# Will this change to a Trainium2 kernel pass its check?

The kernel runs 3 model parts in a row (pe, gru, lumina) on the 8 cores of one Trainium2 chip. It is written with Tile and Bass and kept as a source tree under src/, which a build step joins into one file. The check builds it, runs it in the instruction-level simulator with the race detector on, and compares the outputs with a reference. The source before the change passes.

## The change

~~~diff
--- a/src/pe/attention.py
+++ b/src/pe/attention.py
@@ -4,7 +4,7 @@
 PIECES = ((0, 512), (512, 768))
 BANKS_MAX, BANKS_SCORE, BANKS_OUT, BANKS_EARLY = banks.of("max")[::2], banks.of("score"), banks.of("out"), banks.of("tile")
 JOBS = [(j, h) for j in range(len(CHUNKS)) for h in range(2)]
-LEAD = 1
+SPARE = 9
 EARLY = 2
 LATER = (1, 3)
 class State:
@@ -12,11 +12,14 @@
         self.max_ring, self.score_ring = softmax.Pass(BANKS_MAX), softmax.Pass(BANKS_SCORE)
         self.early_ring = softmax.Pass(BANKS_EARLY)
         self.rows, self.scored, self.weighed, self.inverse, self.divided = {}, {}, {}, {}, {}
-        self.first, self.maxes = [], []
+        self.first, self.maxes, row = [], [], None
         for i, job in enumerate(JOBS):
             first, second, finish = max_units(k, self, job, self.early_ring if i < EARLY else self.max_ring)
-            (self.first if i < EARLY else self.maxes).extend(first)
-            self.maxes += [*second, finish]
+            self.first += first if i < EARLY else []
+            units = second if i < EARLY else first + second
+            self.maxes += [units[0], *([row] if row else []), *units[1:]]
+            row = finish
+        self.maxes.append(row)
     def early(self, k, count):
         for _ in range(count):
             self.first.pop(0)()
@@ -25,14 +28,15 @@
     j, h = job
     _, _, t0, n, _, _ = CHUNKS[j]
     tiles = n // P
+    m, marks = sb.pe_m1[:, h, 0:tiles], []
     def unit(t, i):
         k0, width = PIECES[i]
         softmax.max_unit(k, (ring, s.max_ring)[i], sb.pe_qa[:, h, t0 + t * P : t0 + (t + 1) * P], sb.pe_ka[:, h], k0, width, sb.pe_m2[:, h, t, i : i + 1])
+        if (t, i) == (tiles - 1, 1):
+            k.dve.after(*s.max_ring.read[s.max_ring.count - 1])
+            marks.append(k.dve.mark(nc.vector.reduce_max(out=m, in_=sb.pe_m2[:, h, 0:tiles], axis=AXIS.X)))
     def finish():
-        m = sb.pe_m1[:, h, 0:tiles]
-        k.dve.after(*s.max_ring.read[s.max_ring.count - 1])
-        mark = k.dve.mark(nc.vector.reduce_max(out=m, in_=sb.pe_m2[:, h, 0:tiles], axis=AXIS.X))
-        s.rows[job] = softmax.max_rows(k, m, mark, tiles, s.max_ring, sb.pe_qa[64:65, h, t0 : t0 + n], k.dve)
+        s.rows[job] = softmax.max_rows(k, m, marks[0], tiles, s.max_ring, sb.pe_qa[64:65, h, t0 : t0 + n], k.dve)
     return [lambda t=t: unit(t, 0) for t in range(tiles)], [lambda t=t: unit(t, 1) for t in range(tiles)], finish
 def units_of(job):
     tiles = 512 // CHUNKS[job[0]][3]
@@ -92,16 +96,17 @@
     for call in p.beside:
         maxes.pop(0)()
         call()
-    for _ in range(LEAD):
-        maxes.pop(0)()
+    beside = len(maxes)
     for i in range(len(units) + 2 + LATER[-1]):
         if i < len(units):
             score(k, s, *units[i])
-        if maxes:
+        if i in p.late:
+            p.late[i]()
+        while maxes and len(maxes) > beside - (i + 1) * beside / (len(units) - SPARE):
             maxes.pop(0)()
         if 2 <= i < len(units) + 2:
             job, t, tiles = units[i - 2]
-            k.pe.after(k.dve, p.values[min((t + tiles - 1) // 4, 2)])
+            k.pe.after(k.dve, p.values[2])
             value(k, s, job, t, tiles)
             if t + tiles == TILES:
                 later[i + LATER[0]] = lambda job=job: invert(k, s, job)
--- a/src/pe/first.py
+++ b/src/pe/first.py
@@ -125,16 +125,19 @@
     s.early(k, 1)
     f.value_product(1, 0, 1)
     s.early(k, 2)
+    f.value_product(1, 2, 3)
+    f.values(1)
     p = f.p
     k.norms, p.tables = f.n, f.tables[2]
-    def last():
-        k.pe.after(k.act, k.act.n)
-        f.angled(2, 0)
-        f.summed(2, 0, bank=project.BANK_SPARE)
-        f.values(1)
+    def value_product():
         f.value_product(2, 0, 1)
         p.last = f.marks[2]
-        f.values(2)
-    p.beside = (lambda: None, lambda: f.value_product(1, 2, 3), lambda: None, lambda: None, last)
+    def queries():
+        f.angled(2, 0)
+        k.pe.after(k.pool, k.cols)
+        f.summed(2, 0, bank=project.BANK_SPARE)
+    none = lambda: None
+    p.beside = (none, none, none, value_product, none, lambda: f.values(2))
+    p.late = {0: queries}
     return p, s
 
~~~

## Review

The diff alters the order of max units, moves value products and the last angled step, replaces the wait on k.act.n by one on k.cols, and makes each value wait for p.values[2]. The open question is how begin and the run loop order max units, scores and values.

~~~text
$ cat -n src/pe/attention.py | sed -n '76,140p'
76	def begin(k, p, n):
77	    for which in range(2):
78	        p.turns[0, which].hold(k.pe)
79	    k.pe.after(k.pool, p.blank)
80	    k.pe.after(k.act, n.copied[TILES - 1])
81	    return State(k)
82	def run(k, p, s):
83	    for i in (1, 2):
84	        p.turns[i, 1].hold(k.pe)
85	    for which in range(2):
86	        k.pe.after(k.act, p.raw[2, which])
87	    k.pe.after(*s.early_ring.read[s.early_ring.count - 1])
88	    tables.use(k, tables.ATTENTION)
89	    maxes = s.maxes
90	    units = [unit for job in JOBS for unit in units_of(job)]
91	    later = {}
92	    for call in p.beside:
93	        maxes.pop(0)()
94	        call()
95	    for _ in range(LEAD):
96	        maxes.pop(0)()
97	    for i in range(len(units) + 2 + LATER[-1]):
98	        if i < len(units):
99	            score(k, s, *units[i])
100	        if maxes:
101	            maxes.pop(0)()
102	        if 2 <= i < len(units) + 2:
103	            job, t, tiles = units[i - 2]
104	            k.pe.after(k.dve, p.values[min((t + tiles - 1) // 4, 2)])
105	            value(k, s, job, t, tiles)
106	            if t + tiles == TILES:
107	                later[i + LATER[0]] = lambda job=job: invert(k, s, job)
108	                later[i + LATER[1]] = lambda job=job: divide(k, s, job)
109	        if i in later:
110	            later[i]()
111	    return s
~~~

The diff also edits src/pe/first.py near line 125. This look asks what the class f does in value_product, values, angled and summed.

~~~text
$ cat -n src/pe/first.py | sed -n '1,80p'
1	from src.common import banks, rope
2	from src.common.warm import warm
3	from src.pe import attention, norm, project
4	from src.pe.config import CHUNKS, TILES, by_block
5	IDLE = {0: 10, 1: 3, 2: 3, 3: 3}
6	def blank(k, i):
7	    sb, j, h = k.sb, i // 2 % 2, i % 2
8	    cols = slice(640 * j, 640 * j + 640)
9	    part, value = ((sb.pe_qa[64:128, h, cols], 0.0), (sb.pe_ka[64:128, h, cols], 1.0), (sb.pe_va[:, 5 * h : 5 * h + 5, 64:192], 1.0))[i // 4]
10	    k.pool.after(k.pool, k.pool.n)
11	    return k.pool.chain(k.nc.gpsimd.memset(part, value))
12	class First:
13	    def __init__(self, k, loads):
14	        self.k, self.loads, self.n, self.p = k, loads, norm.Norm(), project.Chunks()
15	        self.angles, self.fold, self.marks, self.tables = rope.Tables(k.sb.pe_angx, project.BANK_SPARE), project.Fold(), {}, {}
16	    def stats(self, *tiles):
17	        for t in tiles:
18	            norm.stats(self.k, self.n, t, self.loads.x[t])
19	            norm.rows(self.k, self.n, t)
20	            if t <= 5:
21	                self.blank(t + 2)
22	    def blank(self, *parts):
23	        for i in parts:
24	            self.p.blank = blank(self.k, i)
25	    def scale(self, t):
26	        norm.scale(self.k, self.n, t)
27	    def turn(self, t):
28	        norm.turn(self.k, self.n, t, banks.of("tile"), project.BANK_SPARE, IDLE.get(t, 0))
29	    def bias(self):
30	        project.fold_bias(self.k, self.fold, self.loads.qkv, self.loads.early)
31	    def gain(self):
32	        project.fold_gain(self.k, self.fold, self.loads.early)
33	    def ready(self, i):
34	        self.k.pe.after(self.k.act, self.fold.bias)
35	        self.k.pe.after(self.k.act, self.n.copied[min(4 * i + 3, TILES - 1)])
36	        self.k.pe.after(self.k.dve, self.fold.scaled)
37	    def product(self, i, which):
38	        project.product(self.k, self.p, i, CHUNKS[i], which)
39	    def value_product(self, i, *tiles):
40	        self.marks[i] = project.value_product(self.k, self.p, i, CHUNKS[i], tiles)
41	    def values(self, i):
42	        project.values(self.k, self.p, i, CHUNKS[i], self.marks[i], self.fold.bias)
43	    def spread(self, i, *parts):
44	        sb, c = self.k.sb, CHUNKS[i]
45	        self.loads.angles.done(self.k.pool)
46	        jobs = [(sb.pe_angn[:, a, c[0] : c[0] + c[1]], by_block(out, c)) for a, out in enumerate((sb.pe_cosT, sb.pe_sinT))]
47	        self.make = self.angles.spread(self.k, jobs, parts)
48	    def table(self, i):
49	        self.tables[i] = self.make()
50	    def angled(self, i, which):
51	        project.angled(self.k, self.p, i, CHUNKS[i], self.tables[i], which)
52	    def summed(self, i, which, line=None, bank=None):
53	        project.summed(self.k, self.p, i, CHUNKS[i], which, line or self.k.act, bank)
54	def run(k, loads):
55	    f = First(k, loads)
56	    loads.consts.done(k.pe)
57	    f.blank(0, 1)
58	    f.stats(0, 1)
59	    f.scale(0)
60	    f.turn(0)
61	    f.stats(2)
62	    f.scale(1)
63	    f.turn(1)
64	    f.stats(3)
65	    f.bias()
66	    f.scale(2)
67	    f.turn(2)
68	    f.stats(4)
69	    f.scale(3)
70	    f.gain()
71	    f.turn(3)
72	    f.scale(4)
73	    f.stats(5)
74	    f.spread(0, 0, 1)
75	    f.stats(6)
76	    f.spread(0, 2, 3)
77	    warm(k, project.BANK_SPARE, 3)
78	    f.ready(0)
79	    f.product(0, 1)
80	    f.turn(4)
~~~

The second part of src/pe/first.py holds the code that the diff edits. This look asks what order the calls have around lines 80 to 143 before the change.

~~~text
$ cat -n src/pe/first.py | sed -n '80,145p'
80	    f.turn(4)
81	    f.product(0, 0)
82	    f.scale(5)
83	    f.turn(5)
84	    f.table(0)
85	    f.stats(7)
86	    f.spread(1, 0, 1)
87	    f.scale(6)
88	    f.turn(6)
89	    f.value_product(0, 0, 1)
90	    f.stats(8)
91	    f.spread(1, 2, 3)
92	    f.scale(7)
93	    f.turn(7)
94	    f.value_product(0, 2, 3)
95	    f.angled(0, 1)
96	    f.angled(0, 0)
97	    f.stats(9)
98	    f.scale(8)
99	    f.summed(0, 1)
100	    f.summed(0, 0, k.dve)
101	    f.table(1)
102	    f.spread(2, 0, 1, 2, 3)
103	    f.blank(8, 9)
104	    f.ready(1)
105	    f.product(1, 1)
106	    f.turn(8)
107	    f.scale(9)
108	    f.turn(9)
109	    f.angled(1, 1)
110	    f.product(1, 0)
111	    s = attention.begin(k, f.p, f.n)
112	    s.early(k, 2)
113	    f.summed(1, 1)
114	    f.table(2)
115	    f.ready(2)
116	    f.product(2, 1)
117	    f.angled(1, 0)
118	    s.early(k, 2)
119	    f.values(0)
120	    f.summed(1, 0)
121	    f.product(2, 0)
122	    f.angled(2, 1)
123	    s.early(k, 1)
124	    f.summed(2, 1)
125	    s.early(k, 1)
126	    f.value_product(1, 0, 1)
127	    s.early(k, 2)
128	    p = f.p
129	    k.norms, p.tables = f.n, f.tables[2]
130	    def last():
131	        k.pe.after(k.act, k.act.n)
132	        f.angled(2, 0)
133	        f.summed(2, 0, bank=project.BANK_SPARE)
134	        f.values(1)
135	        f.value_product(2, 0, 1)
136	        p.last = f.marks[2]
137	        f.values(2)
138	    p.beside = (lambda: None, lambda: f.value_product(1, 2, 3), lambda: None, lambda: None, last)
139	    return p, s
~~~

Lines 111-139 of src/pe/first.py show last() runs angled, summed, values(1), value_product(2) in one go as the fifth beside call. The calls value_product, values, angled and summed go to src/pe/project.py, and their waits are not yet seen. This look asks which banks, marks and waits each of them has.

~~~text
$ cat -n src/pe/project.py | sed -n '1,80p'
1	from src.common import banks, rope
2	from src.common.names import ACT, ALU, P
3	from src.pe.config import KC
4	BANK_Q, BANK_K, BANKS_TURN, BANK_V, BANK_SPARE = (banks.of(n) for n in ("q", "k", "pair", "v", "spare"))
5	class Fold:
6	    scaled = bias = 0
7	def fold_bias(k, f, weights, early):
8	    nc, sb = k.nc, k.sb
9	    weights.done(k.pe)
10	    early.done(k.pe)
11	    ps, pv = sb.bank(BANK_Q), sb.bank(BANK_K)[:, 0:P]
12	    for i in range(2):
13	        for c in range(KC):
14	            nc.tensor.matmul(ps[:, i : i + 1], lhsT=sb.w_qkv[:, i, c], rhs=sb.v_ba[:, c : c + 1], start=(c == 0), stop=False)
15	        inst = nc.tensor.matmul(ps[:, i : i + 1], lhsT=sb.v_bqkv[:, i], rhs=sb.k_ones[0:1, 0:1], start=False, stop=True)
16	    qk = k.pe.mark(inst)
17	    for c in range(KC):
18	        nc.tensor.matmul(pv, lhsT=sb.v_ba[:, c : c + 1].broadcast_to([P, P]), rhs=sb.w_qkv[:, 2, c], start=(c == 0), stop=False)
19	    f.qk, f.v = qk, k.pe.mark(nc.tensor.matmul(pv, lhsT=sb.k_ones[0:1, :], rhs=sb.v_bqkv[:, 2], start=False, stop=True))
20	    k.act.after(k.pe, f.v)
21	    f.bias = k.act.mark(nc.scalar.copy(sb.pe_cvb[:, :], pv))
22	def fold_gain(k, f, early):
23	    nc, sb, ps = k.nc, k.sb, k.sb.bank(BANK_Q)
24	    early.done(k.dve)
25	    gains = k.dve.mark(nc.vector.tensor_copy(sb.v_gaf[:, :], sb.v_ga[:, :]))
26	    k.dve.after(k.pe, f.qk)
27	    nc.vector.tensor_copy(sb.v_cqk[:, :], ps[:, 0:2])
28	    k.dve.after(k.pe, f.v)
29	    k.dve.after(k.dve, gains)
30	    for c in range(KC):
31	        inst = nc.vector.tensor_scalar_mul(sb.w_qkv[:, :, c], sb.w_qkv[:, :, c], sb.v_gaf[:, c : c + 1])
32	    f.scaled = k.dve.mark(inst)
33	class Chunks:
34	    def __init__(self):
35	        self.raw, self.angled, self.turns, self.values = {}, {}, {}, {}
36	def product(k, s, i, chunk, which):
37	    nc, sb = k.nc, k.sb
38	    _, _, t0, n, _, _ = chunk
39	    ps = sb.bank((BANK_Q, BANK_K)[which])[:, 0:n]
40	    k.pe.after(k.act, s.raw.get((i - 1, which)))
41	    for c in range(KC):
42	        inst = nc.tensor.matmul(ps, lhsT=sb.w_qkv[:, which, c], rhs=sb.pe_hT[:, c, t0 : t0 + n], start=(c == 0), stop=(c == KC - 1))
43	    k.act.after(k.pe, k.pe.mark(inst))
44	    k.act.after(k.dve, s.angled.get((i - 2, which)))
45	    s.raw[i, which] = k.act.mark(nc.scalar.activation(out=sb.pe_qb[:, i % 2, which, 0:n], in_=ps, func=ACT.Identity, bias=sb.v_cqk[:, which : which + 1], scale=1.0))
46	def value_product(k, s, i, chunk, tiles):
47	    nc, sb = k.nc, k.sb
48	    _, _, t0, n, _, _ = chunk
49	    ps = sb.bank(BANK_V)[:, 0:n]
50	    k.pe.after(k.dve, s.values.get(i - 1))
51	    for t in tiles:
52	        for c in range(KC):
53	            at = t0 + t * P
54	            inst = nc.tensor.matmul(ps[:, t * P : (t + 1) * P], lhsT=sb.pe_hT[:, c, at : at + P], rhs=sb.w_qkv[:, 2, c], start=(c == 0), stop=(c == KC - 1))
55	    return k.pe.mark(inst)
56	def angled(k, s, i, chunk, tables, which):
57	    sb = k.sb
58	    _, _, t0, n, _, _ = chunk
59	    cols, before = slice(t0, t0 + n), s.turns.get((i - 1, which))
60	    k.dve.after(k.act, tables)
61	    s.angled[i, which] = rope.products(
62	        k, sb.pe_qb[:, i % 2, which, 0:n], (k.act, s.raw[i, which]), sb.pe_cosT[:, cols], sb.pe_sinT[:, cols],
63	        sb.pe_t1[:, which, 0:n], sb.pe_t2[:, which, 0:n], before.turned if before else None,
64	    )
65	def summed(k, s, i, chunk, which, line, bank=None):
66	    sb = k.sb
67	    _, _, t0, n, _, _ = chunk
68	    cols, dst, before = slice(t0, t0 + n), (sb.pe_qa, sb.pe_ka)[which], s.turns.get((i - 1, which))
69	    if before:
70	        before.hold(k.pe)
71	    outs = [(slice(0, 64), dst[0:64, 0, cols], line), (slice(64, 128), dst[0:64, 1, cols], line)]
72	    bank = BANKS_TURN[which] if bank is None else bank
73	    s.turns[i, which] = rope.add(k, s.angled[i, which], bank, n, sb.pe_t1[:, which, 0:n], sb.pe_t2[:, which, 0:n], outs)
74	def values(k, s, i, chunk, mark, bias):
75	    nc, sb = k.nc, k.sb
76	    _, _, t0, n, _, _ = chunk
77	    ps = sb.bank(BANK_V)[:, 0:n].rearrange("p (t f) -> p t f", f=P)
78	    a, tiles = t0 // P, n // P
79	    k.dve.after(k.pe, mark)
80	    k.dve.after(k.act, bias)
~~~

The rings take banks by name from src/common/banks.py, which has not been read. This look asks which bank numbers the names max, score, out, tile and the rest hold.

~~~text
$ cat -n src/common/banks.py | sed -n '1,60p'
1	from src.common.stages import STAGES
2	ROWS = (
3	    ("tile", (0, 1), "start", "qkv", ()),
4	    ("q", (2,), "start", "qkv", ()),
5	    ("k", (3,), "start", "qkv", ()),
6	    ("pair", (4, 5), "start", "qkv", ()),
7	    ("v", (6,), "start", "qkv", ()),
8	    ("spare", (7,), "start", "qkv", ()),
9	    ("max", (0, 1, 2, 3), "qkv", "att", ("tile", "q", "k")),
10	    ("score", (4, 5), "att", "att", ()),
11	    ("out", (6, 7), "att", "att", ()),
12	    ("own", (2, 3), "wo", "wo", ()),
13	    ("wo", (0, 1, 2, 3), "wo", "wo", ("own",)),
14	    ("norm", (4, 5), "wo", "wo", ()),
15	    ("mod", (7,), "wo", "up", ()),
16	    ("warm_wo", (6,), "wo", "wo", ()),
17	    ("up", (0, 1, 2, 3, 6, 7, 4, 5), "up", "up", ("mod",)),
18	    ("down", (0, 1, 2, 3), "down", "down", ()),
19	    ("rows0", (4, 7), "gru_out", "gru_out", ()),
20	    ("gate_rx", (0, 1), "gru", "gru", ()),
21	    ("gate_z", (2, 3), "gru", "gru", ()),
22	    ("gate_h", (4,), "gru", "gru", ()),
23	    ("state", (5, 6), "down", "gru", ()),
24	    ("warm_gru", (7,), "gru", "gru", ()),
25	    ("shift", (7, 3), "gru", "gru", ("gate_z", "warm_gru")),
26	    ("angles", (1,), "gru", "gru", ("gate_rx",)),
27	    ("late", (1, 3), "gru", "gru_out", ("gate_rx", "gate_z", "shift", "angles")),
28	    ("norm_x", (0, 2), "gru_out", "l_in", ()),
29	    ("rows1_late", (5,), "gru_out", "l_in", ()),
30	    ("warm_in", (3,), "l_in", "l_in", ()),
31	    ("pack", (0, 1, 2), "l_qkv", "l_qkv", ()),
32	    ("mean", (3, 4, 5), "l_qkv", "l_qkv", ()),
33	    ("l_v", (6, 7), "l_qkv", "l_qkv", ()),
34	    ("l_score", (0, 1, 2), "l_att", "l_att", ()),
35	    ("l_max", (3, 4, 5), "l_att", "l_att", ()),
36	    ("l_out", (3, 4, 5), "l_att", "l_att", ("l_max",)),
37	    ("l_row", (6, 7), "l_att", "l_att", ()),
38	    ("warm_att", (7,), "l_att", "l_att", ("l_row",)),
39	    ("early", (7,), "l_att", "l_att", ("l_row", "warm_att")),
40	    ("part", (0, 1, 2, 6), "l_wo", "l_wo", ()),
41	    ("sum", (7, 0), "l_wo", "l_wo", ("part",)),
42	    ("rows1_early", (2,), "l_wo", "l_wo", ("part",)),
43	    ("l_norm", (3, 4), "l_wo", "l_wo", ()),
44	    ("warm_wo2", (5,), "l_wo", "l_wo", ()),
45	    ("gate", (0, 2), "l_ff", "l_ff", ()),
46	    ("gated", (1, 6), "l_ff", "l_ff", ()),
47	    ("part2", (3, 4, 5, 7), "l_down", "l_down", ()),
48	    ("sum2", (0, 6), "l_down", "l_down", ()),
49	    ("rows2", (1, 2), "l_down", "l_down", ()),
50	)
51	def checked(rows):
52	    stage, table = STAGES.index, {}
53	    for i, (name, banks, first, last, _) in enumerate(rows):
54	        for other, others, a, b, _ in rows[:i]:
55	            meet = stage(first) <= stage(b) and stage(a) <= stage(last) and set(banks) & set(others)
56	            assert not meet or other in rows[i][4], (other, name)
57	        table[name] = banks
58	    return table
59	TABLE = checked(ROWS)
60	def of(name):
~~~

The diff replaces the wait on k.act.n by one on k.cols before BANK_SPARE is written. The waits and marks come from k.pe, k.dve, k.act and k.pool objects whose class has not been read. This look asks where after, mark, chain, hold, done and k.cols are defined in src/.

~~~text
$ grep -rnE 'def (after|mark|chain|hold|done|sync|scatter|release|wait|cols)|\.cols\b|k\.norms|p\.late|p\.beside|LEAD' src
src/main.py:19:        self.up_done, self.wo_done, self.down_done, self.cols, self.mod, self.norms, self.send_free = {}, 0, 0, 0, 0, None, 0
src/pe/first.py:129:    k.norms, p.tables = f.n, f.tables[2]
src/pe/first.py:138:    p.beside = (lambda: None, lambda: f.value_product(1, 2, 3), lambda: None, lambda: None, last)
src/pe/output.py:22:    k.dve.after(k.pool, k.cols)
src/pe/layer.py:33:    k.cols = vectors.turn(k, loads.late, project.BANK_SPARE)
src/pe/layer.py:34:    silu = mod.condition(k, (k.pool, k.cols))
src/pe/attention.py:7:LEAD = 1
src/pe/attention.py:92:    for call in p.beside:
src/pe/attention.py:95:    for _ in range(LEAD):
src/common/lines.py:7:    def mark(self, inst):
src/common/lines.py:11:    def chain(self, inst):
src/common/lines.py:15:    def after(self, line, value):
src/common/lines.py:26:    def done(self, line):
src/common/stream.py:21:    def wait(self, line, key):
src/common/rope.py:32:    def hold(self, line):
src/common/exchange.py:16:    def scatter(self, key, dst, src, behind=None):
~~~

Banks: max is 0 to 3, score 4 and 5, out 6 and 7, with v in 6 and spare in 7; k.cols is set at src/pe/layer.py:33. This look asks what runs between first.run and attention.run in src/pe/layer.py.

~~~text
$ cat -n src/pe/layer.py | sed -n '1,70p'
1	from src.common import banks, consts, tables, vectors
2	from src.common.lines import Batch
3	from src.common.warm import warm
4	from src.gru import layer as gru_layer
5	from src.lumina import layer as lumina_layer
6	from src.lumina import load as lumina_load
7	from src.lumina import mod
8	from src.pe import attention, first, load, mlp, output, project
9	from src.pe.config import TILES
10	class Loads:
11	    def __init__(self, k):
12	        tc = k.tc
13	        self.early, self.late, self.consts, self.qkv = (Batch(tc, n) for n in ("early", "late", "consts", "qkv"))
14	        self.angles, self.own = Batch(tc, "angles"), Batch(tc, "own")
15	        self.x = [Batch(tc, f"x{t}") for t in range(TILES)]
16	def start(k):
17	    loads = Loads(k)
18	    load.x_and_weights(k, loads.x, loads.qkv)
19	    consts.load(k, loads.consts)
20	    tables.use(k, tables.GATES)
21	    vectors.load_early(k, loads.early)
22	    load.angles(k, loads.angles)
23	    vectors.load_late(k, loads.late)
24	    return loads
25	def run(k):
26	    nc, sb = k.nc, k.sb
27	    loads = start(k)
28	    loads.x[TILES - 1].done(k.sp)
29	    for key, out, in_ in (*load.output_weights(k), *load.up_weights(k), *load.down_weights(k)[:4]):
30	        k.stream.push(key, out, in_)
31	    projected, s = first.run(k, loads)
32	    k.pe.after(k.act, projected.tables)
33	    k.cols = vectors.turn(k, loads.late, project.BANK_SPARE)
34	    silu = mod.condition(k, (k.pool, k.cols))
35	    attention.run(k, projected, s)
36	    k.sp.after(k.pe, projected.last)
37	    k.sp.after(k.dve, projected.turns[2, 0].raw)
38	    load.own_rows(k, loads.own)
39	    for key, out, in_ in (*load.down_weights(k)[4:], *lumina_load.mod_weights(k)[:1]):
40	        k.stream.push(key, out, in_)
41	    warm(k, attention.BANKS_SCORE[1], 12)
42	    mod_loads = lumina_load.mod_weights(k)
43	    k.x.arrived(k.sp, "mix2")
44	    for (key, out, in_), free in zip(mod_loads[1:3], ((k.pe, s.weighed[2, 1, 9]), (k.dve, s.divided[2, 1]))):
45	        k.stream.push(key, out, in_, [free])
46	    x_mark = output.own_transposed(k, loads.own, (s.max_ring.read[s.max_ring.count - 1],) * 2)
47	    k.stream.push(*mod_loads[3], [(k.dve, x_mark)])
48	    def idle(i):
49	        if i == 0:
50	            k.pe.after(k.dve, s.divided[2, 1])
51	            mod.columns(k, silu, (6, 7))
52	            warm(k, banks.of("warm_wo"), 4)
53	        else:
54	            k.mod = mod.columns(k, silu, (0, 1, 2, 3, 4, 5, 8))
55	            warm(k, banks.of("warm_wo"), 4)
56	    h2 = output.run(k, x_mark, s, idle)
57	    tables.use(k, tables.GELU)
58	    act, x2_mark = mlp.up(k, h2, (mod.BANK, mod.send(k, k.mod, h2)))
59	    tables.use(k, tables.GATES)
60	    for line in (k.act, k.dve):
61	        k.x.departed(line, k.x.sent)
62	    gru_layer.prefetch(k, lumina_load.projection_weights(k))
63	    lumina_layer.prefetch_early(k)
64	    k.gains = mod.gains(k)
65	    entry = gru_layer.Entry(k, gru_layer.small_loads(k, [(k.pe, k.wo_done)]))
66	    angles = lumina_layer.Angles(k)
67	    return mlp.down(k, act, x2_mark, entry.chunk), entry, angles
~~~

The grep put hold in src/common/rope.py:32, the module of products, add and Tables. This look asks which waits they make and who reads the bank of summed and of table.

~~~text
$ cat -n src/common/rope.py | sed -n '1,75p'
1	from src.common.names import P
2	class Tables:
3	    def __init__(self, wide, bank):
4	        self.wide, self.bank, self.turned, self.copied = wide, bank, 0, 0
5	    def spread(self, k, jobs, parts=range(4)):
6	        nc, copies = k.nc, [(i, h) for i in range(len(jobs)) for h in range(2)]
7	        k.pool.after(k.pe, self.turned)
8	        for i, h in (copies[part] for part in parts):
9	            angles = jobs[i][0]
10	            n = angles.shape[1]
11	            src = angles.unsqueeze(3).broadcast_to([P, n, 32, 2])
12	            spread = k.pool.mark(nc.gpsimd.tensor_copy(self.wide[:, 4 * i : 4 * i + n, h], src))
13	        return lambda: self.turn(k, jobs, spread)
14	    def turn(self, k, jobs, spread):
15	        nc, sb = k.nc, k.sb
16	        k.pe.after(k.pool, spread)
17	        k.pe.after(k.act, self.copied)
18	        ps = sb.bank_bf(self.bank)
19	        for i, (angles, _) in enumerate(jobs):
20	            for t in range(angles.shape[1]):
21	                src = self.wide[:, 4 * i + t].rearrange("p h i two -> p (h i two)")
22	                inst = nc.tensor.transpose(ps[:, (4 * i + t) * P : (4 * i + t + 1) * P], src, sb.k_ident[:, :])
23	        self.turned = k.pe.mark(inst)
24	        k.act.after(k.pe, self.turned)
25	        for i, (angles, out) in enumerate(jobs):
26	            cols = ps[:, 4 * i * P : (4 * i + angles.shape[1]) * P]
27	            self.copied = k.act.mark(nc.scalar.copy(out, cols.rearrange("p (t c b) -> p t c b", c=8, b=16)))
28	        return self.copied
29	class Turn:
30	    def __init__(self, raw, turned, read):
31	        self.raw, self.turned, self.read = raw, turned, read
32	    def hold(self, line):
33	        for pair in self.read:
34	            line.after(*pair)
35	def products(k, raw, raw_mark, cos, sin, t1, t2, free):
36	    k.dve.after(*raw_mark)
37	    k.dve.after(k.pe, free)
38	    k.nc.vector.tensor_mul(t1, raw, cos)
39	    return k.dve.mark(k.nc.vector.tensor_mul(t2, raw, sin))
40	def add(k, mark, bank, n, t1, t2, outs):
41	    nc, sb = k.nc, k.sb
42	    ps = sb.bank(bank)[:, 0:n]
43	    k.pe.after(k.dve, mark)
44	    nc.tensor.matmul(ps, lhsT=sb.k_ident[:, :], rhs=t1, start=True, stop=False)
45	    turned = k.pe.mark(nc.tensor.matmul(ps, lhsT=sb.k_turn[:, :], rhs=t2, start=False, stop=True))
46	    read = []
47	    for rows, dst, line in outs:
48	        line.after(k.pe, turned)
49	        read.append((line, line.mark((nc.scalar.copy if line is k.act else nc.vector.tensor_copy)(dst, ps[rows]))))
50	    return Turn(mark, turned, read)
~~~

In old last(), summed precedes value_product, so p.last also covered its matmuls; the change reverses that. Line 33 of src/pe/layer.py calls vectors.turn with bank 7 and sets k.cols, a mark on the Pool line. This look asks which engine reads bank 7 in vectors.turn and what marks close that read.

~~~text
$ cat -n src/common/vectors.py | sed -n '30,80p'
30	    assert i + count <= rows
31	    return k.sb.v_cols[:, at + i : at + i + count]
32	def rows_of(ap):
33	    flat = ap[:, :].flatten() if len(ap.shape) == 2 else ap[:]
34	    return flat.rearrange("(r p) -> r p", p=P)
35	def load_early(k, batch):
36	    sb, ins, engine = k.sb, k.ins, k.nc.gpsimd
37	    batch.load(engine, sb.v_ga[:, :], ins["pe_g_a"][:].rearrange("(p c) -> p c", c=8))
38	    batch.load(engine, sb.v_ba[:, :], ins["pe_b_a"][:].rearrange("(p c) -> p c", c=8))
39	    for i, name in enumerate(("pe_b_q", "pe_b_k", "pe_b_v")):
40	        batch.load(engine, sb.v_bqkv[:, i], ins[name][:].rearrange("(r p) -> r p", r=1))
41	def load_late(k, batch):
42	    ins, engine = k.ins, k.nc.sync
43	    for name, n in LIST:
44	        batch.load(engine, k.sb.v_rows[COL[name][0] : COL[name][0] + n, :], rows_of(ins[name]))
45	    for name, a, b in HEADS:
46	        at = COL[name][0]
47	        for i, src in enumerate((a, b)):
48	            batch.load(engine, k.sb.v_rows[at : at + 1, 64 * i : 64 * i + 64], ins[src][:].rearrange("(r p) -> r p", r=1))
49	def turn(k, batch, bank):
50	    nc, sb = k.nc, k.sb
51	    n = N_ALL
52	    ps = sb.bank_bf(bank)[:, 0:n]
53	    batch.done(k.pe)
54	    k.act.after(k.pe, k.pe.mark(nc.tensor.transpose(ps, sb.v_rows[0:n, :], sb.k_ident[0:n, 0:n])))
55	    k.pool.after(k.act, k.act.mark(nc.scalar.copy(sb.v_cols[:, 0:n], ps)))
56	    nc.gpsimd.tensor_mul(sb.v_bols[:, :], col(k, "pe_b_o", 0, 8), col(k, "pe_ls_a", 0, 8))
57	    return k.pool.chain(nc.gpsimd.tensor_mul(sb.v_bdls[:, :], col(k, "pe_b_down", 0, 8), col(k, "pe_ls_m", 0, 8)))
~~~

vectors.turn's ACT copy of bank 7 precedes the Pool mark k.cols, so line 57 orders that read. Lines 36-40 of src/pe/layer.py make the SP engine wait for p.last and turns[2,0].raw before loading own rows. src/pe/load.py holds own_rows, down_weights and the rest, and no line of it is known yet. This look asks which tiles these loads write.

~~~text
$ cat -n src/pe/load.py | sed -n '1,40p'
1	from concourse import bass
2	from src.pe.config import TILES
3	from src.pe.plan import DN_HEAD
4	def x_and_weights(k, tiles, weights):
5	    names = iter(enumerate(("pe_w_q", "pe_w_k", "pe_w_v")))
6	    for t in range(TILES):
7	        tiles[t].load(k.nc.sync, k.sb.pe_x[:, t], k.ins["pe_x"][t * 128 : (t + 1) * 128, :])
8	        if t in (1, 2, 3):
9	            i, name = next(names)
10	            weights.load(k.nc.sync, k.sb.w_qkv[:, i], k.ins[name][:, :].rearrange("(p k) n -> p k n", k=8))
11	def angles(k, batch):
12	    for i, name in enumerate(("pe_cos", "pe_sin")):
13	        batch.load(k.nc.sync, k.sb.pe_angn[:, i], k.ins[name][:, :].rearrange("(t p) d -> p t d", p=128))
14	def own_rows(k, batch):
15	    nc, sb = k.nc, k.sb
16	    x = k.ins["pe_x"][:, :].rearrange("(i c b) d -> c i b d", c=8, b=16)
17	    mine = x[bass.ds(k.pid, 1)]
18	    batch.load(nc.sync, sb.pe_xo[:, 0], mine[0:1, 0:8].squeeze(0))
19	    batch.load(nc.sync, sb.pe_xo[0:32, 1], mine[0:1, 8:10].squeeze(0))
20	def output_weights(k):
21	    src = k.ins["pe_w_o"][:, :].rearrange("(k p) n -> p k n", p=128)
22	    return [(f"w_o{i}", k.sb.w_o[:, 4 * i : 4 * i + 4], src[:, 4 * i : 4 * i + 4]) for i in range(2)]
23	def up_weights(k):
24	    src = k.ins["pe_w_up"][:, :].rearrange("(k p) (g n) -> p g k n", p=128, n=512)
25	    return [(f"w_up{g}", k.sb.w_up[:, g], src[:, g]) for g in range(8)]
26	def down_weights(k):
27	    src = k.ins["pe_w_down"][:, :].rearrange("(j p) n -> p j n", p=128)
28	    head = DN_HEAD // 4
29	    out = [(f"w_dn{g}", k.sb.w_dn[:, 4 * g : 4 * g + 4], src[:, 4 * g : 4 * g + 4]) for g in range(head)]
30	    for g in range(head, 8):
31	        at = 4 * g - DN_HEAD
32	        out.append((f"w_dn{g}", k.sb.w_dn_tail[:, at : at + 4], src[:, 4 * g : 4 * g + 4]))
33	    return out
~~~

stream.push is called at lines 29-30, 40, 45 and 47 of src/pe/layer.py, some with a free list. This look asks what src/common/stream.py does with the SP queue and the stream order.

~~~text
$ cat -n src/common/stream.py | sed -n '1,40p'
1	LANES = 6
2	class Stream:
3	    def __init__(self, tc, sp):
4	        self.sp = sp
5	        self.sems = [tc.alloc_semaphore(f"stream_{i}") for i in range(LANES)]
6	        self.count = 0
7	        self.at = {}
8	    def push(self, key, out, in_, free=(), most=LANES):
9	        i, lane = self.count, self.count % LANES
10	        if i >= most:
11	            self.arrived(self.sp, i - most)
12	        for line, mark in free:
13	            self.sp.after(line, mark)
14	        self.sp.e.dma_start(out=out, in_=in_).then_inc(self.sems[lane], 16)
15	        self.at[key] = i
16	        self.count += 1
17	    def pieces(self, key, parts, free=(), most=LANES):
18	        for i, (out, in_) in enumerate(parts):
19	            self.push((key, i), out, in_, free, most)
20	        self.at[key] = self.count - 1, len(parts)
21	    def wait(self, line, key):
22	        last, count = self.at[key] if isinstance(self.at[key], tuple) else (self.at[key], 1)
23	        for i in range(max(last - count + 1, last - LANES + 1), last + 1):
24	            self.arrived(line, i)
25	    def arrived(self, line, i):
26	        lane, value = i % LANES, 16 * (i // LANES + 1)
27	        name = f"stream_{lane}"
28	        if line.seen.get(name, 0) < value:
29	            line.e.wait_ge(self.sems[lane], value)
30	            line.seen[name] = value
~~~

w_dn_tail is written by the pushes of down_weights(k)[4:]; stream.push waits for older stream loads and the free list. This look asks what W_DN and DN_HEAD are and how rows are placed.

~~~text
$ cat -n src/pe/plan.py | sed -n '1,60p'
1	from src.common.names import BF, F32, P
2	W_QKV, W_O, W_UP, W_DN, A0 = 4096, 10240, 26624, 92160, 157696
3	X_TILES = W_DN + 45056
4	DN_HEAD = 16
5	ROWS = (
6	    ("w_qkv", W_QKV, (P, 3, 8, P), BF, "start", "qkv"),
7	    ("w_o", W_O, (P, 8, 1024), BF, "start", "wo"),
8	    ("w_up", W_UP, (P, 8, 8, 512), BF, "start", "up"),
9	    ("w_dn", W_DN, (P, DN_HEAD, 1024), BF, "start", "down"),
10	    ("w_dn_tail", W_DN + DN_HEAD * 2048, (P, 32 - DN_HEAD, 1024), BF, "att", "down"),
11	    ("pe_x", X_TILES, (P, 10, 1024), BF, "start", "qkv"),
12	    ("pe_hT", A0, (P, 8, 1280), BF, "start", "qkv"),
13	    ("pe_hn", W_DN + 32768, (P, 4, 1024), BF, "start", "qkv"),
14	    ("pe_qb", A0 + 20736, (P, 2, 2, 512), BF, "start", "qkv"),
15	    ("pe_t1", A0 + 26624, (P, 2, 512), BF, "start", "qkv"),
16	    ("pe_t2", W_DN + 40960, (P, 2, 512), BF, "start", "qkv"),
17	    ("pe_cvb", A0 + 28672, (P, P), F32, "start", "qkv"),
18	    ("pe_qa", A0 + 29184, (P, 2, 1280), BF, "start", "att"),
19	    ("pe_ka", A0 + 34304, (P, 2, 1280), BF, "start", "att"),
20	    ("pe_va", A0 + 39424, (P, 10, 256), BF, "start", "att"),
21	    ("pe_cosT", A0 + 44544, (P, 1280), BF, "start", "qkv"),
22	    ("pe_sinT", A0 + 47104, (P, 1280), BF, "start", "qkv"),
23	    ("pe_mixall", A0 + 49664, (P, 8, 160), BF, "start", "wo"),
24	    ("v_bqkv", A0 + 53504, (1, 3, P), BF, "start", "qkv"),
25	    ("pe_angn", A0 + 52224, (P, 2, 10, 32), BF, "start", "qkv"),
26	    ("pe_angx", W_DN + 43008, (P, 8, 2, 32, 2), BF, "start", "qkv"),
27	    ("pe_PT0", A0, (P, 10, 512), BF, "att", "att"),
28	    ("pe_PT1", A0 + 10240, (P, 10, 512), BF, "att", "att"),
29	    ("pe_m2", A0 + 20480, (P, 2, 4, 2), F32, "att", "att"),
30	    ("pe_m1", A0 + 20608, (P, 2, 4), BF, "att", "att"),
31	    ("pe_ln", A0 + 20672, (P, 512), F32, "att", "att"),
32	    ("pe_rl", A0 + 22720, (P, 512), F32, "att", "att"),
33	    ("pe_mix", A0 + 24768, (P, 8, 160), BF, "att", "wo"),
34	    ("pe_xo", A0 + 44544, (P, 2, 1024), BF, "att", "att"),
35	    ("pe_xT", A0 + 52224, (P, 8, 160), BF, "att", "wo"),
36	    ("pe_x2", A0, (P, 8, 160), F32, "wo", "down"),
37	    ("pe_x2b", A0 + 5120, (P, 8, 160), BF, "wo", "wo"),
38	    ("pe_c", A0 + 7680, (P, 8, 160), F32, "wo", "wo"),
39	    ("pe_sq", A0 + 12800, (P, 8, 160), BF, "wo", "wo"),
40	    ("pe_h2", A0 + 15360, (P, 8, 160), BF, "wo", "up"),
41	    ("pe_rstd", A0 + 17920, (P, 2, 160), F32, "wo", "wo"),
42	    ("pe_hid", A0 + 29184, (P, 32, 160), BF, "up", "down"),
43	    ("pe_y0", A0 + 19200, (P, 8, 160), BF, "down", "l_att"),
44	    ("pe_y0n", A0 + 21760, (P, 2, 1024), BF, "down", "l_qkv"),
45	)
~~~

W_DN 92160 and DN_HEAD 16 put w_dn_tail at offset 32768 and pe_t2 at 40960 behind W_DN, so they share bytes. The pushes at lines 39-40 of src/pe/layer.py follow two SP waits at lines 36-37. A DMA by SP into w_dn_tail may now be unordered with a PE read of pe_t2.

## Verdict

1. The change moves summed(2, 0) from last() to p.late[0], after score 0, and sets p.last from value_product(2, 0, 1), now emitted earlier, in the fourth beside call.
2. Before, first.py:133-136 put summed ahead of value_product on PE, so the SP wait on p.last at layer.py:36 also covered its read of pe_t2 (rope.py:45).
3. Now p.last is older than that read. The wait at layer.py:37 covers turns[2, 0].raw, the DVE products, not the matmul. stream.py:8-14 adds waits for older loads alone, since the pushes at layer.py:39-40 give no free list.
4. plan.py:2-16 places pe_t2 at W_DN + 40960. w_dn_tail starts at 32768, and its second push (w_dn5, load.py:30-32) starts at 32768 + 4 * 2048 = 40960: the same bytes.
5. Closed: bank 7, by k.cols after the ACT copy (vectors.py:54-57) and the older wait on tables (layer.py:32); banks 4 and 5, by the turns[2, 1] hold at attention.py:83-84; bank 6, by p.values[2]. Waits name marks already emitted, so no cycle.
6. The risk that weighs most is the w_dn5 DMA write against the PE read of pe_t2; it likely fires, as a data race.

Forecast: data race.

## The check

~~~text
tile_stack_pe_gru_lumina.py: 47 modules, 2087 lines
E   concourse.bass_interp.WorkerRaceCondition: Worker process crashed during simulation: 1 (exit code 1), 2 (exit code 1), 3 (exit code 1), 4 (exit code 1), 5 (exit code 1), 6 (exit code 1), 7 (exit code 1), 8 (exit code 1)
E   Worker 1 raised bass_rust.RaceCondition: Single-core race (core 0)
E   WRITE(timed_kernel/w_dn_tail_121) without proper synchronization with prior op READ(timed_kernel/pe_t2_127) which is PE instruction #313, but this WRITE is only synchronized with PE instructions through #310. The current op is SDMA packets on HWDGE queue of SP (qSPDynamicHW) engines 0,1,2,3,4,5,6,7,8,9,10,11,12,13,14,15 (#47 on engine 0).
E   Prior Instruction I-976 :  PE Matmult out=[dt.float32@psum_banks_set+3584:[[4096, 128], [1, 256]]] in=[dt.bfloat16@timed_kernel/pe_t2_127_set:[[1024, 128], [1, 256]], dt.bfloat16@timed_kernel/k_mats_101_set+128:[[512, 128], [1, 128]]] start_tensor_calc=False stop_tensor_calc=True tile_size=(128, 128) tile_position=(0, 0)  update:S[line_pe]++1 layer=timed_kernel
E   Current Instruction I-1464 :  SP DMACopy wait:S[stream_3]>=32 out=[dt.bfloat16@timed_kernel/w_dn_tail_121_set+4096:[[16384, 128], [1024, 4], [1, 1024]]] in=[dt.bfloat16@pe_w_down_set+2621440:[[1024, 128], [131072, 4], [1, 1024]]] queue=qSPDynamicHW mode=Copy oob_is_err=True cce_op=AluOpType.bypass single_packet=False ant_dge_precooked=True  update:S[stream_3]+=16 layer=timed_kernel
E   Prior READ AP: PhysicalAccessPattern(ap=[[1024, 128], [1, 256]], offset=0, dtype=dt.bfloat16, dynamic_ap_info=None, memref='timed_kernel/pe_t2_127', memsetref='timed_kernel/pe_t2_127_set', shape_register=None, bass_ap=None)
E   Current WRITE AP: PhysicalAccessPattern(ap=[[16384, 128], [1024, 4], [1, 1024]], offset=4096, dtype=dt.bfloat16, dynamic_ap_info=None, memref='timed_kernel/w_dn_tail_121', memsetref='timed_kernel/w_dn_tail_121_set', shape_register=None, bass_ap=None)
E   Shadow view of prior READ:506
E   Shadow view of current WRITE:622
E   Prior Instruction Traceback:
E     File "test_sim_stack_pe_gru_lumina.py", line 1161, in test_tile_stack_pe_gru_lumina
E       _rtest()
E     File "test_sim_stack_pe_gru_lumina.py", line 867, in test_tile_stack_pe_gru_lumina
E       _ret = tile_stack_pe_gru_lumina_kernel(tc, ins, outs)
E     File "src/main.py:36, in tile_stack_pe_gru_lumina_kernel
E       schedule__run(k)
E     File "src/schedule.py:15, in schedule__run
E       schedule__stages(k)
E     File "src/schedule.py:20, in schedule__stages
E       y, entry, angles = pe_layer__run(k)
E     File "src/pe/layer.py:35, in pe_layer__run
E       pe_attention__run(k, projected, s)
E     File "src/pe/attention.py:104, in pe_attention__run
E       p.late[i]()
E     File "src/pe/first.py:138, in queries
E       f.summed(2, 0, bank=pe_project__BANK_SPARE)
E     File "src/pe/first.py:53, in summed
E       pe_project__summed(self.k, self.p, i, pe_config__CHUNKS[i], which, line or self.k.act, bank)
E     File "src/pe/project.py:73, in pe_project__summed
E       s.turns[i, which] = common_rope__add(k, s.angled[i, which], bank, n, sb.pe_t1[:, which, 0:n], sb.pe_t2[:, which, 0:n], outs)
E     File "src/common/rope.py:45, in common_rope__add
E       turned = k.pe.mark(nc.tensor.matmul(ps, lhsT=sb.k_turn[:, :], rhs=t2, start=False, stop=True))
E   Current Instruction Traceback:
E     File "test_sim_stack_pe_gru_lumina.py", line 1161, in test_tile_stack_pe_gru_lumina
E       _rtest()
E     File "test_sim_stack_pe_gru_lumina.py", line 867, in test_tile_stack_pe_gru_lumina
E       _ret = tile_stack_pe_gru_lumina_kernel(tc, ins, outs)
E     File "src/main.py:36, in tile_stack_pe_gru_lumina_kernel
E       schedule__run(k)
E     File "src/schedule.py:15, in schedule__run
...
E     File "src/common/stream.py:14, in push
E       self.sp.e.dma_start(out=out, in_=in_).then_inc(self.sems[lane], 16)
E   caused by RuntimeError: in instruction I-1464: OpDebugInfo(OpDebugInfoData { op_name: None, tensorizer_id: None, filename: Some("tile_stack_pe_gru_lumina.py"), lineno: Some(119), bass_funcname: Some("common_stream__Stream.push"), kernel_name: Some("test_tile_stack_pe_gru_lumina:timed_kernel"), 
E   (The other workers' errors are in this exception's `raised`, and on stderr.)
1 failed
~~~

## Finding the cause

The check reports that the SP write of w_dn_tail is ordered with PE only through #310, before the pe_t2 read, PE #313. This look asks how the changed src/pe/first.py sets p.last around its nested functions.

~~~text
$ cat -n src/pe/first.py | sed -n '120,144p'
120	    f.summed(1, 0)
121	    f.product(2, 0)
122	    f.angled(2, 1)
123	    s.early(k, 1)
124	    f.summed(2, 1)
125	    s.early(k, 1)
126	    f.value_product(1, 0, 1)
127	    s.early(k, 2)
128	    f.value_product(1, 2, 3)
129	    f.values(1)
130	    p = f.p
131	    k.norms, p.tables = f.n, f.tables[2]
132	    def value_product():
133	        f.value_product(2, 0, 1)
134	        p.last = f.marks[2]
135	    def queries():
136	        f.angled(2, 0)
137	        k.pe.after(k.pool, k.cols)
138	        f.summed(2, 0, bank=project.BANK_SPARE)
139	    none = lambda: None
140	    p.beside = (none, none, none, value_product, none, lambda: f.values(2))
141	    p.late = {0: queries}
142	    return p, s
~~~

src/pe/layer.py:36 makes SP wait for projected.last. This look asks which lines of the whole of src/ set or read that mark.

~~~text
$ grep -rnE '\.last\b' src
src/pe/first.py:134:        p.last = f.marks[2]
src/pe/layer.py:36:    k.sp.after(k.pe, projected.last)
src/gru/layer.py:22:        self.last = mark
src/gru/layer.py:32:    steps.run(k, g, entry.last, {0: start, 4: beside((angles, fold.shift)), 5: seed}, fills)
~~~

The printed error shows the race of worker 1 alone. This look asks whether check.log names other races or tensors in the other workers.

~~~text
$ grep -rnE 'without proper synchronization|Race\b|Single-core race' check.log
34:bass_rust.RaceCondition: Single-core race (core 1)
106:bass_rust.RaceCondition: Single-core race (core 2)
178:bass_rust.RaceCondition: Single-core race (core 0)
250:bass_rust.RaceCondition: Single-core race (core 4)
322:bass_rust.RaceCondition: Single-core race (core 5)
394:bass_rust.RaceCondition: Single-core race (core 6)
466:bass_rust.RaceCondition: Single-core race (core 3)
538:bass_rust.RaceCondition: Single-core race (core 7)
607:E   Worker 1 raised bass_rust.RaceCondition: Single-core race (core 0)
608:E   WRITE(timed_kernel/w_dn_tail_121) without proper synchronization with prior op READ(timed_kernel/pe_t2_127) which is PE instruction #313, but this WRITE is only synchronized with PE instructions through #310. The current op is SDMA packets on HWDGE queue of SP (qSPDynamicHW) engines 0,1,2,3,4,5,6,7,8,9,10,11,12
~~~

The grep shows p.last set at src/pe/first.py:134 and read at src/pe/layer.py:36, the one reader of that mark; check.log names a single-core race for each of the 8 cores, and the pe_t2 and w_dn_tail pair is printed for worker 1. It is open whether the check still reports a race once p.last is taken from summed(2, 0).

The message names the SP DMA write of w_dn_tail against the PE read of pe_t2, PE #313, while SP knows PE through #310. The read is rope.py:45, reached from queries at first.py:138. SP waits at layer.py:36 for projected.last, which first.py:134 sets from value_product(2, 0, 1), and at layer.py:37 for the DVE products. The push at layer.py:39-40 of w_dn5 then writes W_DN + 40960, the bytes of pe_t2 (plan.py:10 and 16). The old last() put summed(2, 0) on PE ahead of value_product(2, 0, 1), so the mark covered it. The change moved summed(2, 0) to p.late[0], after score 0, but left p.last at value_product.

~~~diff
--- a/src/pe/first.py
+++ b/src/pe/first.py
@@ -131,11 +131,11 @@
     k.norms, p.tables = f.n, f.tables[2]
     def value_product():
         f.value_product(2, 0, 1)
-        p.last = f.marks[2]
     def queries():
         f.angled(2, 0)
         k.pe.after(k.pool, k.cols)
         f.summed(2, 0, bank=project.BANK_SPARE)
+        p.last = p.turns[2, 0].turned
     none = lambda: None
     p.beside = (none, none, none, value_product, none, lambda: f.values(2))
     p.late = {0: queries}
~~~

The check likely passes: SP then waits for the PE mark of the second matmul of summed(2, 0), which follows value_product(2, 0, 1) in PE order, so both the pe_t2 read and the w_qkv and pe_hT reads precede the loads.

~~~text
tile_stack_pe_gru_lumina.py: 47 modules, 2087 lines
Relative error of output 0 in the simulator: 2.944e-03
Relative error of output 1 in the simulator: 4.073e-03
Relative error of output 2 in the simulator: 4.553e-03
1 passed
~~~

The fix was run again with one part left out at a time (lines of the changed kernel):
- src/pe/first.py:134: not needed, the check passes without it.
- src/pe/first.py:139: needed, the last part left.

What is left of the fix, which passes:

~~~diff
--- a/src/pe/first.py
+++ b/src/pe/first.py
@@ -136,6 +136,7 @@
         f.angled(2, 0)
         k.pe.after(k.pool, k.cols)
         f.summed(2, 0, bank=project.BANK_SPARE)
+        p.last = p.turns[2, 0].turned
     none = lambda: None
     p.beside = (none, none, none, value_product, none, lambda: f.values(2))
     p.late = {0: queries}
~~~

## Why

In src/pe/plan.py, pe_t2 starts at W_DN + 40960, inside w_dn_tail. The changed src/pe/first.py moves summed(2, 0), whose second matmul reads pe_t2 on PE, behind value_product(2, 0, 1), yet p.last still marks value_product. In src/pe/layer.py SP waits for p.last and for the DVE products, then pushes the w_dn_tail loads. The check reported a RaceCondition: the write was synchronized with PE through #310, and the read was PE #313. With p.last set from turns[2, 0].turned after summed, the check passed, also when that line was all that was left of the fix.

In these runs, the w_dn_tail loads held when p.last marked PE work at or after the matmul of summed(2, 0) that reads pe_t2, and failed when p.last marked earlier PE work.

Read before the verdict: src/pe/attention.py:76-140, src/pe/first.py:1-80, src/pe/first.py:80-145, src/pe/project.py:1-80, src/common/banks.py:1-60, src/pe/layer.py:1-70, src/common/rope.py:1-75, src/common/vectors.py:30-80, src/pe/load.py:1-40, src/common/stream.py:1-40, src/pe/plan.py:1-60.
